# Will this change to a Trainium2 kernel pass its check?

The kernel runs 3 model parts in a row (w2v, aftf, olmo1) on the 8 cores of one Trainium2 chip. It is written with Tile and Bass and kept as a source tree under src/, which a build step joins into one file. The check builds it, runs it in the instruction-level simulator with the race detector on, and compares the outputs with a reference. The source before the change passes.

## The change

~~~diff
--- a/src/aftf/load.py
+++ b/src/aftf/load.py
@@ -3,17 +3,19 @@
 def vectors(K):
     nc, i, s = K.nc, K.ins, K.A["vec2_b"]
     for name, c, n in (("g_a", GA, 8), ("b_a", BA, 8), ("b_q", BQ, 1), ("b_k", BK, 1), ("b_v", BV, 1), ("g_m", GM, 8), ("b_m", BM, 8)):
-        nc.scalar.dma_start(out=s[:, c : c + n], in_=i["aftf_" + name][:].rearrange("(p k) -> p k", k=n))
-    nc.scalar.dma_start(out=s[:, BUP : BUP + 4], in_=i["aftf_b_mup"][:].rearrange("(j p) -> p j", p=128), allow_slow_non_contiguous=True)
-    nc.gpsimd.tensor_copy(K.A["vec2"][:, 0:39], s[:, 0:39])
-    nc.scalar.dma_start(out=K.A["bkrow"][:, :], in_=i["aftf_b_k"][:].unsqueeze(0))
+        nc.sync.dma_start(out=s[:, c : c + n], in_=i["aftf_" + name][:].rearrange("(p k) -> p k", k=n))
+    nc.sync.dma_start(out=s[:, BUP : BUP + 4], in_=i["aftf_b_mup"][:].rearrange("(j p) -> p j", p=128), allow_slow_non_contiguous=True)
+    nc.sync.dma_start(out=K.A["bkrow"][:, :], in_=i["aftf_b_k"][:].unsqueeze(0))
+def cast(K):
+    K.nc.gpsimd.tensor_copy(K.A["vec2"][:, 0:39], K.A["vec2_b"][:, 0:39])
 def biases(K):
     nc, i = K.nc, K.ins
-    nc.scalar.dma_start(out=K.A["bo2"][:, :], in_=i["aftf_b_o"][:].unsqueeze(0).broadcast_to([64, 1024]))
-    nc.scalar.dma_start(out=K.A["bd2"][:, :], in_=i["aftf_b_mdown"][:].unsqueeze(0).broadcast_to([64, 1024]))
+    nc.sync.dma_start(out=K.A["bo2"][:, :], in_=i["aftf_b_o"][:].unsqueeze(0).broadcast_to([64, 1024]))
+    nc.sync.dma_start(out=K.A["bd2"][:, :], in_=i["aftf_b_mdown"][:].unsqueeze(0).broadcast_to([64, 1024]))
+def positions(K):
+    return [blocked(K, "pos", "aftf_pos")]
 def early(K):
     return [
-        blocked(K, "pos", "aftf_pos"),
         *(folded(K, f"w{n}2", "aftf_w_" + n) for n in "kvq"),
         folded(K, "wup2", "aftf_w_mup"),
         blocked(K, "wdn2", "aftf_w_mdown"),
--- a/src/aftf/mix.py
+++ b/src/aftf/mix.py
@@ -1,4 +1,5 @@
 from src.aftf.config import BQ, BV
+from src.aftf.near import columns
 from src.common.section import section
 from src.common.types import ACTF, ALU, AX
 def project(K, s, bank, w, bias_row=None):
@@ -21,8 +22,7 @@
     nc = K.nc
     s.pe.wait(ready)
     for r in range(4):
-        cols = slice(128 * r, 512)
-        step = nc.tensor.matmul(K.A.bank(bank)[:, cols], lhsT=src[:, r, :], rhs=K.A["nearT"][:, r, cols], start=r == 0, stop=r == 3, skip_group_check=True)
+        step = nc.tensor.matmul(K.A.bank(bank)[:, 128 * r : 512], lhsT=src[:, r, :], rhs=K.A["nearT"][:, columns(r)], start=r == 0, stop=r == 3, skip_group_check=True)
     return s.pe.tick(step)
 def run(K):
     nc, a = K.nc, K.A
--- a/src/aftf/near.py
+++ b/src/aftf/near.py
@@ -1,5 +1,8 @@
 from src.common.section import section
 from src.common.types import ACTF, ALU, AX
+def columns(r):
+    start = (0, 512, 896, 1152)[r]
+    return slice(start, start + 512 - 128 * r)
 def run(K):
     nc, a = K.nc, K.A
     pos, nearT, m = a["pos"], a["nearT"], a["negmax"]
@@ -18,7 +21,7 @@
             for t in range(r, 4):
                 step = nc.tensor.transpose(ps[:, 128 * t : 128 * t + 128], pos[:, t, 128 * r : 128 * r + 128], a["ident"][:, :])
             s.dve.wait(s.pe.tick(step))
-            emptied.append(s.dve.tick(nc.vector.tensor_copy(nearT[:, r, 128 * r : 512], ps[:, 128 * r : 512])))
+            emptied.append(s.dve.tick(nc.vector.tensor_copy(nearT[:, columns(r)], ps[:, 128 * r : 512])))
         s.last(s.pe, pos, a["ident"])
         s.last(s.act, m)
         s.last(s.dve, nearT, a.pair[2])
--- a/src/aftf/plan.py
+++ b/src/aftf/plan.py
@@ -2,7 +2,7 @@
 KB = 1024
 PLAN = {
     "pos": (42 * KB, (128, 4, 512), BF16, 0, 9),
-    "nearT": (16 * KB, (128, 4, 512), BF16, 6, 10),
+    "nearT": (156 * KB + 256, (128, 1280), BF16, 0, 10),
     "wq2": (22 * KB, (128, 8, 128), BF16, 0, 10),
     "wk2": (24 * KB, (128, 8, 128), BF16, 0, 10),
     "wv2": (20 * KB, (128, 8, 128), BF16, 0, 10),
@@ -10,7 +10,7 @@
     "wdn2": (34 * KB, (128, 4, 1024), BF16, 0, 14),
     "wo2": (70 * KB, (128, 8, 1024), BF16, 8, 12),
     "x1_s": (123 * KB + 512, (128, 8, 64), BF16, 8, 10),
-    "x1_d": (135 * KB, (128, 8, 512), BF16, 0, 10),
+    "x1_d": (135 * KB, (128, 8, 512), BF16, 7, 10),
     "heT": (62 * KB, (128, 512), BF16, 10, 10),
     "hvT": (63 * KB, (128, 512), BF16, 10, 10),
     "sig": (64 * KB, (128, 512), BF16, 10, 10),
@@ -30,9 +30,9 @@
     "bo2": (199 * KB, (64, 1024), BF16, 5, 8),
     "bd2": (201 * KB, (64, 1024), BF16, 5, 15),
     "vec2": (197 * KB + 160, (128, 40), F32, 0, 15),
-    "vec2_b": (198 * KB, (128, 40), BF16, 0, 5),
+    "vec2_b": (198 * KB, (128, 40), BF16, 0, 7),
     "stg2": (197 * KB + 512, (128, 3, 16), F32, 4, 15),
-    "negmax": (198 * KB + 512, (128, 8), F32, 5, 10),
+    "negmax": (198 * KB + 512, (128, 8), F32, 0, 10),
     "bkrow": (198 * KB + 128, (1, 128), BF16, 0, 10),
 }
 
--- a/src/common/arena.py
+++ b/src/common/arena.py
@@ -17,7 +17,7 @@
         check(plan)
         base = nc.lookup_mloc(slab).addr
         self.t = {n: nc.alloc_sbuf_tensor_at(n, list(s), t, offset=base + o) for n, (o, s, t, _, _) in plan.items()}
-        for name, shape in (("y0_root", [1280, 1024]), ("y1_root", [512, 1024]), ("y2_root", [256, 2048])):
+        for name, shape in (("y0_root", [1280, 1024]), ("y1_root", [512, 1024]), ("y2_root0", [128, 2048]), ("y2_root1", [128, 2048])):
             self.t[name] = nc.dram_tensor(name, shape, BF16)
         self.pair = [nc.alloc_psum_tensor(f"pair{i}", [128, 2, 512], F32) for i in range(PAIRS)]
     def __getitem__(self, name):
--- a/src/common/project.py
+++ b/src/common/project.py
@@ -1,16 +1,22 @@
 from src.common import norms
 from src.common.section import section
 from src.common.types import ALU
-def run(K, p):
-    nc, a = K.nc, K.A
-    mix, w, x, z, T = a[p.mix], a[p.w], a[p.x], a[p.z], p.T
-    sc = a[p.scratch][0:T, p.row, :]
+def matmuls(K, p):
+    nc, a, T = K.nc, K.A, p.T
+    mix, w = a[p.mix], a[p.w]
     with section(K, "project_" + p.x) as s:
         for half in range(2):
+            for r in range(8):
+                cols = slice(512 * half, 512 * half + 512)
+                mm = nc.tensor.matmul(a.bank(p.bank + half)[0:T, :], lhsT=mix[:, r, :], rhs=w[:, r, cols], start=r == 0, stop=r == 7)
+            s.pe.tick(mm)
+        s.last(s.pe, mix, w, a.pair[p.bank // 2])
+def norm(K, p):
+    nc, a, T = K.nc, K.A, p.T
+    x, z, sc = a[p.x], a[p.z], a[p.scratch][0:T, p.row, :]
+    with section(K, "norm_" + p.x) as s:
+        for half in range(2):
             ps, cols = a.bank(p.bank + half), slice(512 * half, 512 * half + 512)
-            for r in range(8):
-                mm = nc.tensor.matmul(ps[0:T, :], lhsT=mix[:, r, :], rhs=w[:, r, cols], start=r == 0, stop=r == 7)
-            s.dve.wait(s.pe.tick(mm))
             s.dve.wait(s.dve.tick(nc.vector.tensor_tensor(out=x[:, cols], in0=x[:, cols], in1=ps[0:T, :], op=ALU.add)))
             ready = s.dve.tick(nc.vector.bn_stats(out=sc[:, 2 + 6 * half : 8 + 6 * half], in_=x[:, cols]))
         ready = norms.rstd(s, nc, sc, p.eps, a["power"][0:T, 0:1], norms.mean_var(s, nc, sc, ready))
@@ -18,7 +24,6 @@
         ready = s.dve.tick(norms.normalize(nc, z[0:T, :], x[:, :], sc))
         s.pool.wait(ready)
         s.pool.tick(nc.gpsimd.tensor_tensor(out=x[:, :], in0=x[:, :], in1=a[p.after][0:T, :], op=ALU.add))
-        s.last(s.pe, mix, w)
         s.last(s.dve, z, a.pair[p.bank // 2])
         s.last(s.pool, x, a[p.scratch], a["power"], a[p.after])
 def columns(K, p):
--- a/src/common/stores.py
+++ b/src/common/stores.py
@@ -5,8 +5,8 @@
         return [(rows(dst, first, step, 32 * rank, 32), src[32 * h : 32 * h + 32, :]) for h, (first, step) in enumerate(stripes)]
     exchange.to_root(K, dst, parts)
 def send_columns(K, dst, src):
-    exchange.to_root(K, dst, lambda rank: [(dst[:, 256 * rank : 256 * rank + 256].rearrange("(i p) n -> p i n", i=2), src[:, :, :])])
-def store(K, out, src):
+    exchange.to_root(K, dst, lambda rank: [(dst[:, 256 * rank : 256 * rank + 256], src[:, :])])
+def store(K, out, src, row=0):
     with K.tc.If(K.rank == 0):
-        K.nc.sync.dma_start(out=K.outs[out][:, :], in_=src[:, :])
+        K.nc.sync.dma_start(out=K.outs[out][row : row + src.shape[0], :], in_=src[:, :])
 
--- a/src/olmo1/down.py
+++ b/src/olmo1/down.py
@@ -5,23 +5,19 @@
     nc.gpsimd.memset(f[:, :], 0.0)
     nc.gpsimd.affine_select(out=f[:, :], in_=f[:, :], pattern=[[-1, 224]], compare_op=ALU.not_equal, fill=1.0, base=96, channel_multiplier=1)
     nc.gpsimd.tensor_copy(b[:, :], f[:, :])
-def run(K):
+def run(K, i):
     nc, a = K.nc, K.A
-    sel, res, y, dn = a["sel"], a["res3"], a["y3"], [a[f"dn{q}"] for q in range(4)]
-    with section(K, "down_olmo1") as s:
-        hid = [a[f"hid3_d{q}"] for q in range(4)]
-        out = [a.bank(4 + 2 * i)[:, 0:256] for i in range(2)]
-        for i in range(2):
-            for r in range(4):
-                nc.tensor.matmul(out[i], lhsT=sel[:, 96 - 32 * r : 224 - 32 * r], rhs=res[:, 4 * i + r, :], start=r == 0, stop=False)
+    sel, res, y, out = a["sel"], a["res3"], a[f"y3_{i}"], a.bank(4 + 2 * i)[:, 0:256]
+    with section(K, f"down_olmo1_{i}") as s:
+        for r in range(4):
+            nc.tensor.matmul(out, lhsT=sel[:, 96 - 32 * r : 224 - 32 * r], rhs=res[:, 4 * i + r, :], start=r == 0, stop=False)
         for j in range(8):
-            for i in range(2):
-                for r in range(8):
-                    c = 256 * (j % 2) + 128 * i
-                    step = nc.tensor.matmul(out[i], lhsT=hid[j // 2][:, r, c : c + 128], rhs=dn[j // 2][:, r, j % 2, :], start=False, stop=j == 7 and r == 7)
-                if j == 7:
-                    s.dve.wait(s.pe.tick(step))
-                    s.dve.tick(nc.vector.tensor_copy(y[:, i, :], out[i]))
-        s.last(s.pe, *hid, sel, res, *dn)
-        s.last(s.dve, y, a.pair[2], a.pair[3])
+            hid, dn, c = a[f"hid3_d{j // 2}"], a[f"dn{j // 2}"], 256 * (j % 2) + 128 * i
+            for r in range(8):
+                step = nc.tensor.matmul(out, lhsT=hid[:, r, c : c + 128], rhs=dn[:, r, j % 2, :], start=False, stop=j == 7 and r == 7)
+            s.last(s.pe, hid, dn)
+        s.dve.wait(s.pe.tick(step))
+        s.dve.tick(nc.vector.tensor_copy(y[:, :], out))
+        s.last(s.pe, sel, res)
+        s.last(s.dve, y, a.pair[2 + i])
 
--- a/src/olmo1/load.py
+++ b/src/olmo1/load.py
@@ -1,7 +1,8 @@
 def vectors(K):
     nc, s = K.nc, K.A["vec3_b"]
-    nc.scalar.dma_start(out=s[:, :].rearrange("p (h k) -> p h k", h=2), in_=K.ins["olmo1_g_m"][:].rearrange("(h p k) -> p h k", h=2, k=8))
-    nc.gpsimd.tensor_copy(K.A["vec3"][:, :], s[:, :])
+    nc.sync.dma_start(out=s[:, :].rearrange("p (h k) -> p h k", h=2), in_=K.ins["olmo1_g_m"][:].rearrange("(h p k) -> p h k", h=2, k=8))
+def cast(K):
+    K.nc.gpsimd.tensor_copy(K.A["vec3"][:, :], K.A["vec3_b"][:, :])
 def gate_up(K, q):
     c, loads = slice(256 * q, 256 * q + 256), []
     for w, src in (("gate", "w_gate"), ("upw", "w_up")):
--- a/src/olmo1/plan.py
+++ b/src/olmo1/plan.py
@@ -3,8 +3,8 @@
 GATE_AT = (0, 46, 86, 70)
 DOWN_AT = (26, 34, 181, 143)
 PLAN = {
-    **{f"gate{i}": (GATE_AT[i] * KB, (128, 2, 8, 256), BF16, (8, 9, 12, 13)[i], 16) for i in range(4)},
-    **{f"upw{i}": (GATE_AT[i] * KB + 8 * KB, (128, 2, 8, 256), BF16, (8, 9, 12, 13)[i], 16) for i in range(4)},
+    **{f"gate{i}": (GATE_AT[i] * KB, (128, 2, 8, 256), BF16, (2, 2, 12, 13)[i], 16) for i in range(4)},
+    **{f"upw{i}": (GATE_AT[i] * KB + 8 * KB, (128, 2, 8, 256), BF16, (2, 2, 12, 13)[i], 16) for i in range(4)},
     **{f"dn{i}": (DOWN_AT[i] * KB, (128, 8, 2, 256), BF16, (15, 15, 14, 14)[i], 17) for i in range(4)},
     "z3_s": (67 * KB, (128, 16, 32), BF16, 15, 16),
     "z3_d": (135 * KB, (128, 8, 512), BF16, 11, 16),
@@ -15,7 +15,7 @@
     **{f"hid3_d{q}": ((102 + 8 * q) * KB, (128, 8, 512), BF16, 16, 17) for q in range(4)},
     "sg0": (178 * KB, (128, 256), F32, 16, 16),
     "sg1": (179 * KB, (128, 256), F32, 16, 16),
-    "y3": (177 * KB, (128, 2, 256), BF16, 17, 17),
+    **{f"y3_{i}": (177 * KB + 512 * i, (128, 256), BF16, 17, 17) for i in range(2)},
     "y2c": (16 * KB, (32, 8, 256), BF16, 15, 17),
     "vec3": (197 * KB + 320, (128, 16), F32, 0, 15),
     "vec3_b": (197 * KB + 384, (128, 16), BF16, 0, 5),
--- a/src/schedule.py
+++ b/src/schedule.py
@@ -22,94 +22,104 @@
             stages(K)
 def stages(K):
     a, load_ = K.A, K.stream.issue
-    A, B, (C, D) = GROUP["A"], GROUP["B"], aftf_groups.STRIPES
+    A, B, (C, D), P = GROUP["A"], GROUP["B"], aftf_groups.STRIPES, aftf_groups.PROJECT
     load_(K, "first", load.first(K))
     load.vectors(K)
     load.biases(K)
+    load_(K, "heads", aftf_load.positions(K) + load.heads(K))
     consts.make(K)
-    with exchange.round_of(K, 9, "h0_d0", "h0_d1", "mixA_d", "mixB_d", "hA_d", "hB_d", "pA_d0", "pA_d1", "x1_d"):
+    with exchange.round_of(K, 7, "h0_d0", "h0_d1", "mixA_d", "mixB_d", "hA_d", "pA_d0", "pA_d1"):
         w2v_enter.run(K, 0)
-        load.cast(K)
+        load.cast(K, 0, 16)
         for b in range(2):
             project.columns(K, w2v_enter.COLUMNS[b])
             gather_rows(K, f"h0_d{b}", f"h0_s{b}")
             if b == 0:
                 w2v_enter.run(K, 1)
+        load.cast(K, 16, 39)
         load.residual(K)
+        near.run(K)
         qkv.run(K, 0)
         qkv.run(K, 1, load.second(K) + aftf_load.early(K))
+        aftf_load.vectors(K)
+        olmo1_load.vectors(K)
+        aftf_load.biases(K)
         both = attend.Attend(K, (w2v.A, w2v.B))
         attend.steps(K, both, 12)
         scatter(K, "mixA_d", "mixA_s")
-        aftf_load.vectors(K)
-        olmo1_load.vectors(K)
-        aftf_load.biases(K)
-        attend.steps(K, both, 3)
-        project.run(K, A)
-        attend.steps(K, both, 2)
+        attend.steps(K, both, 4)
+        project.matmuls(K, A)
+        project.norm(K, A)
         project.columns(K, A)
         gather_rows(K, "hA_d", "hA_s")
-        attend.steps(K, both, 4)
-        mlp.run(K, A, range(4))
+        attend.steps(K, both, 5)
+        mlp.run(K, A, range(4), loads=olmo1_load.gate_up(K, 0) + olmo1_load.gate_up(K, 1))
         mlp.run(K, A, downs=range(4), beside=both)
         scatter(K, "pA_d0", "pA_s0")
         mlp.run(K, A, downs=range(4, 8))
         scatter(K, "pA_d1", "pA_s1")
         scatter(K, "mixB_d", "mixB_s")
-        near.run(K)
+        aftf_load.cast(K)
+        olmo1_load.cast(K)
+    with exchange.round_of(K, 5, "x1_d", "hB_d", "mix2_d", "h2_d0", "h2_d1"):
         finish.run(K, A)
         enter.run(K, a["yA"])
-        load_(K, "olmo1_0", olmo1_load.gate_up(K, 0))
-        project.run(K, B)
+        project.matmuls(K, B)
         project.columns(K, aftf_groups.ENTER)
         gather_rows(K, "x1_d", "x1_s")
+        project.norm(K, B)
         project.columns(K, B)
         gather_rows(K, "hB_d", "hB_s")
         load_(K, "aftf_late", aftf_load.late(K))
-    mix.run(K)
-    mlp.run(K, B, range(4), loads=olmo1_load.gate_up(K, 1))
-    with exchange.round_of(K, 11, "y0_root", "mix2_d", "h2_d0", "h2_d1", "p2_0_d0", "p2_0_d1", "p2_1_d0", "p2_1_d1", "pB_d0", "pB_d1", "z3_d"):
+        mix.run(K)
         scatter(K, "mix2_d", "mix2_s")
-        mlp.run(K, B, downs=(0, 1, 2, 3))
-        project.run(K, aftf_groups.PROJECT)
-        mlp.run(K, B, downs=(4, 5))
+        mlp.run(K, B, range(3))
+        project.matmuls(K, P)
+        project.norm(K, P)
+        mlp.run(K, B, (3,))
         for p in (C, D):
             project.columns(K, p)
             gather_rows(K, p.hd, p.h)
-        mlp.run(K, B, downs=(6, 7))
-        mlp.run(K, C, range(4), range(4), loads=olmo1_load.gate_up(K, 2) + olmo1_load.gate_up(K, 3))
+        mlp.run(K, B, downs=(0, 1, 2, 3))
+    with exchange.round_of(K, 8, "y0_root", "p2_0_d0", "p2_0_d1", "p2_1_d0", "p2_1_d1", "pB_d0", "pB_d1", "z3_d"):
+        mlp.run(K, C, range(4), range(4), loads=olmo1_load.gate_up(K, 3))
         scatter(K, "p2_0_d0", "p2_0_s0")
         mlp.run(K, C, downs=range(4, 8))
         scatter(K, "p2_0_d1", "p2_0_s1")
         mlp.run(K, D, range(4))
         finish.run(K, C)
         olmo1_enter.run(K, a["y2"])
-        mlp.run(K, D, downs=range(2))
+        mlp.run(K, B, downs=(4, 5))
         olmo1_enter.columns(K)
         exchange.gather(K, a["z3_d"][:, :, :], a["z3_s"][:, :, :].rearrange("p c t -> p (c t)"))
+        mlp.run(K, B, downs=(6, 7))
         scatter(K, "pB_d0", "pB_s0")
         scatter(K, "pB_d1", "pB_s1")
-        mlp.run(K, D, downs=range(2, 8))
+        mlp.run(K, D, downs=range(8), loads=olmo1_load.gate_up(K, 2))
         scatter(K, "p2_1_d0", "p2_1_s0")
         scatter(K, "p2_1_d1", "p2_1_s1")
         stores.send_stripes(K, a["y0_root"], w2v.A.stripes, a["yA"])
+        gateup.quarter(K, 0)
         finish.run(K, B)
         finish.run(K, D)
-    with exchange.round_of(K, 8, "y0_root", "y1_root", "res3", "hid3_d0", "hid3_d1", "hid3_d2", "hid3_d3", "y2_root"):
+    with exchange.round_of(K, 9, "y0_root", "y1_root", "res3", "hid3_d0", "hid3_d1", "hid3_d2", "hid3_d3", "y2_root0", "y2_root1"):
         scatter(K, "res3", "y2c")
         down.selector(K)
         load_(K, "olmo1_4", olmo1_load.down(K, 0) + olmo1_load.down(K, 1) + olmo1_load.down(K, 2) + olmo1_load.down(K, 3))
         for q in range(4):
-            gateup.quarter(K, q)
+            if q:
+                gateup.quarter(K, q)
             exchange.gather(K, a[f"hid3_d{q}"][:, :, :], a[f"hid3_s{q}"][:, :, :].rearrange("p j t -> p (j t)"))
-            if q == 0:
+            if q == 1:
                 stores.send_stripes(K, a["y0_root"], w2v.B.stripes, a["yB"])
                 stores.send_stripes(K, a["y1_root"], ((0, 1), (256, 1)), a["y2"])
         stores.store(K, 0, a["y0_root"])
         stores.store(K, 1, a["y1_root"])
-        down.run(K)
-        stores.send_columns(K, a["y2_root"], a["y3"])
-    stores.store(K, 2, a["y2_root"])
+        for i in range(2):
+            down.run(K, i)
+            stores.send_columns(K, a[f"y2_root{i}"], a[f"y3_{i}"])
+    for i in range(2):
+        stores.store(K, 2, a[f"y2_root{i}"], 128 * i)
 def gather_rows(K, dst, src):
     exchange.gather(K, K.A[dst][:, :, :], K.A[src][:, :, :].rearrange("p k t -> p (k t)"))
 def scatter(K, dst, src):
--- a/src/w2v/load.py
+++ b/src/w2v/load.py
@@ -13,16 +13,18 @@
         t = K.A[f"x{g.name}b"]
         for h, (start, step) in enumerate(g.stripes):
             out.append((t, t[32 * h : 32 * h + 32, :], rows(x, start, step, K.rank * 32, 32)))
-    return out + [folded(K, f"w{n}1", "w2v_w_" + n) for n in "vkq"]
+    return out
+def heads(K):
+    return [folded(K, f"w{n}1", "w2v_w_" + n) for n in "vkq"]
 def second(K):
     return [blocked(K, "wo1", "w2v_w_o"), folded(K, "wup1", "w2v_w_up"), blocked(K, "wdn1", "w2v_w_down")]
 def vectors(K):
     nc, i, s = K.nc, K.ins, K.A["vec1_b"]
-    for name, c, n in (("g_a", GA, 8), ("b_a", BA, 8), ("b_q", BQ, 1), ("b_k", BK, 1), ("b_v", BV, 1), ("g_m", GM, 8), ("b_m", BM, 8)):
+    for name, c, n in (("g_a", GA, 8), ("b_a", BA, 8), ("b_v", BV, 1), ("b_k", BK, 1), ("b_q", BQ, 1), ("g_m", GM, 8), ("b_m", BM, 8)):
         nc.scalar.dma_start(out=s[:, c : c + n], in_=i["w2v_" + name][:].rearrange("(p k) -> p k", k=n))
     nc.scalar.dma_start(out=s[:, BUP : BUP + 4], in_=i["w2v_b_up"][:].rearrange("(j p) -> p j", p=128), allow_slow_non_contiguous=True)
-def cast(K):
-    K.nc.gpsimd.tensor_copy(K.A["vec1"][:, 0:39], K.A["vec1_b"][:, 0:39])
+def cast(K, c0, c1):
+    K.nc.gpsimd.tensor_copy(K.A["vec1"][:, c0:c1], K.A["vec1_b"][:, c0:c1])
 def biases(K):
     nc, i, a = K.nc, K.ins, K.A
     nc.scalar.dma_start(out=a["bo1"][:, :], in_=i["w2v_b_o"][:].unsqueeze(0).broadcast_to([96, 1024]))
--- a/src/w2v/plan.py
+++ b/src/w2v/plan.py
@@ -1,22 +1,22 @@
 from src.common.types import BF16, F32
 KB = 1024
 PLAN = {
-    **{f"xe{b}": ((155 + 2 * b) * KB, (80, 1024), BF16, 0, 0) for b in range(2)},
-    **{f"h0_s{b}": (159 * KB + 1280 * b, (128, 8, 80), BF16, 0, 1) for b in range(2)},
+    **{f"xe{b}": ((46 + 2 * b) * KB, (80, 1024), BF16, 0, 0) for b in range(2)},
+    **{f"h0_s{b}": (50 * KB + 1280 * b, (128, 8, 80), BF16, 0, 1) for b in range(2)},
     **{f"h0_d{b}": (10 * KB * b, (128, 8, 640), BF16, 0, 1) for b in range(2)},
     "wq1": (121 * KB, (128, 8, 128), BF16, 0, 1),
     "wk1": (123 * KB, (128, 8, 128), BF16, 0, 1),
     "wv1": (125 * KB, (128, 8, 128), BF16, 0, 1),
     "vT": (190 * KB, (128, 640), BF16, 1, 1),
-    "qA": (46 * KB, (128, 512), BF16, 1, 6),
-    "qB": (47 * KB, (128, 768), BF16, 1, 6),
-    "kT": (48 * KB + 512, (128, 1280), BF16, 1, 6),
-    "v": (51 * KB, (128, 10, 128), BF16, 1, 6),
-    "p0": (54 * KB, (128, 640), BF16, 2, 6),
-    "p1": (54 * KB + 1280, (128, 640), BF16, 2, 6),
-    "p2": (54 * KB + 2560, (128, 640), BF16, 2, 6),
-    "p3": (54 * KB + 3840, (128, 640), BF16, 2, 6),
-    **{f"pT{i}": ((0, 181)[i // 2] * KB + 4480 * (i % 2), (128, 5, 448), BF16, 2, 6) for i in range(4)},
+    "qA": (135 * KB, (128, 512), BF16, 1, 6),
+    "qB": (136 * KB, (128, 768), BF16, 1, 6),
+    "kT": (137 * KB + 512, (128, 1280), BF16, 1, 6),
+    "v": (140 * KB, (128, 10, 128), BF16, 1, 6),
+    "p0": (142 * KB + 512, (128, 640), BF16, 2, 6),
+    "p1": (142 * KB + 1792, (128, 640), BF16, 2, 6),
+    "p2": (142 * KB + 3072, (128, 640), BF16, 2, 6),
+    "p3": (142 * KB + 4352, (128, 640), BF16, 2, 6),
+    **{f"pT{i}": ((181 * KB, 147 * KB + 512)[i // 2] + 4480 * (i % 2), (128, 5, 448), BF16, 2, 6) for i in range(4)},
     "wo1": (70 * KB, (128, 8, 1024), BF16, 0, 7),
     "wup1": (86 * KB, (128, 8, 512), BF16, 0, 9),
     "wdn1": (94 * KB, (128, 4, 1024), BF16, 0, 11),
@@ -31,8 +31,8 @@
     "hA_s": (121 * KB, (128, 8, 64), BF16, 4, 6),
     "hB_s": (122 * KB, (128, 8, 96), BF16, 7, 9),
     "hA_d": (127 * KB, (128, 8, 512), BF16, 0, 6),
-    "hB_d": (143 * KB, (128, 8, 768), BF16, 0, 9),
-    "hidA": (155 * KB, (128, 4, 512), BF16, 6, 6),
+    "hB_d": (143 * KB, (128, 8, 768), BF16, 7, 9),
+    "hidA": (159 * KB, (128, 4, 512), BF16, 6, 6),
     "hidB": (159 * KB, (128, 4, 768), BF16, 9, 11),
     **{f"pA_s{h}": (165 * KB + 4096 * h, (128, 8, 256), BF16, 6, 8) for h in range(2)},
     **{f"pA_d{h}": (173 * KB + 4096 * h, (128, 8, 256), BF16, 0, 8) for h in range(2)},
@@ -40,7 +40,7 @@
     **{f"pB_d{h}": (143 * KB + 6144 * h, (128, 8, 384), BF16, 11, 13) for h in range(2)},
     "yA": (193 * KB, (64, 1024), BF16, 8, 10),
     "yB": (195 * KB, (96, 1024), BF16, 13, 14),
-    "vec1_b": (199 * KB, (128, 40), BF16, 0, 0),
+    "vec1_b": (199 * KB, (128, 40), BF16, 0, 1),
     "vec1": (197 * KB, (128, 40), F32, 0, 13),
     "bo1": (66 * KB, (96, 1024), BF16, 0, 1),
     "bd1": (68 * KB, (96, 1024), BF16, 0, 13),
~~~

## Review

The change moves tiles in the arena, splits exchange rounds and reorders loads. Which files make up src/, so that the arena code and the files that the schedule calls can be opened?

~~~text
$ wc -l src/*
    1 src/NAME
    3 src/aftf/config.py
   14 src/aftf/enter.py
   10 src/aftf/groups.py
   22 src/aftf/load.py
   57 src/aftf/mix.py
   24 src/aftf/near.py
   37 src/aftf/plan.py
  206 src/build.py
   28 src/common/arena.py
   15 src/common/consts.py
   21 src/common/context.py
   37 src/common/exchange.py
   16 src/common/finish.py
   58 src/common/mlp.py
   16 src/common/norms.py
   37 src/common/project.py
   40 src/common/section.py
   11 src/common/stores.py
   26 src/common/stream.py
    5 src/common/types.py
    6 src/main.py
    2 src/olmo1/config.py
   26 src/olmo1/down.py
   31 src/olmo1/enter.py
   22 src/olmo1/gateup.py
   15 src/olmo1/load.py
   22 src/olmo1/plan.py
  116 src/schedule.py
    8 src/shards.py
   98 src/w2v/attend.py
   22 src/w2v/config.py
   15 src/w2v/enter.py
   10 src/w2v/groups.py
   33 src/w2v/load.py
   51 src/w2v/plan.py
   45 src/w2v/qkv.py
 1206 total
~~~

What does check(plan) in src/common/arena.py verify about overlap of byte ranges and the two stage numbers, and what does bank return?

~~~text
$ cat -n src/common/arena.py | sed -n '1,28p'
1	from src.common.types import BF16, F32
2	SIZE = 207 * 1024
3	PAIRS = 4
4	def width(shape, dtype):
5	    n = 4 if dtype == F32 else 2
6	    for d in shape[1:]:
7	        n *= d
8	    return n
9	def check(plan):
10	    rows = [(o, o + width(s, t), a, b, n) for n, (o, s, t, a, b) in plan.items()]
11	    for i, (lo, hi, a, b, n) in enumerate(rows):
12	        assert hi <= SIZE and lo % 32 == 0, f"{n} ends at {hi}"
13	        for lo2, hi2, a2, b2, n2 in rows[:i]:
14	            assert hi <= lo2 or hi2 <= lo or b < a2 or b2 < a, f"{n} and {n2} share bytes in stages {max(a, a2)}..{min(b, b2)}"
15	class Arena:
16	    def __init__(self, nc, slab, plan):
17	        check(plan)
18	        base = nc.lookup_mloc(slab).addr
19	        self.t = {n: nc.alloc_sbuf_tensor_at(n, list(s), t, offset=base + o) for n, (o, s, t, _, _) in plan.items()}
20	        for name, shape in (("y0_root", [1280, 1024]), ("y1_root", [512, 1024]), ("y2_root", [256, 2048])):
21	            self.t[name] = nc.dram_tensor(name, shape, BF16)
22	        self.pair = [nc.alloc_psum_tensor(f"pair{i}", [128, 2, 512], F32) for i in range(PAIRS)]
23	    def __getitem__(self, name):
24	        return self.t[name]
25	    def bank(self, i):
26	        return self.pair[i // 2][:, i % 2, :]
27	    def half(self, i):
28	        return self.pair[i // 2][:, i % 2, :].bitcast(BF16)
~~~

For each pair of tiles, check asserts that the byte ranges or the declared stages are disjoint. Which tiles, offsets and stages does src/aftf/plan.py list before the change?

~~~text
$ cat -n src/aftf/plan.py | sed -n '1,37p'
1	from src.common.types import BF16, F32
2	KB = 1024
3	PLAN = {
4	    "pos": (42 * KB, (128, 4, 512), BF16, 0, 9),
5	    "nearT": (16 * KB, (128, 4, 512), BF16, 6, 10),
6	    "wq2": (22 * KB, (128, 8, 128), BF16, 0, 10),
7	    "wk2": (24 * KB, (128, 8, 128), BF16, 0, 10),
8	    "wv2": (20 * KB, (128, 8, 128), BF16, 0, 10),
9	    "wup2": (26 * KB, (128, 8, 512), BF16, 0, 14),
10	    "wdn2": (34 * KB, (128, 4, 1024), BF16, 0, 14),
11	    "wo2": (70 * KB, (128, 8, 1024), BF16, 8, 12),
12	    "x1_s": (123 * KB + 512, (128, 8, 64), BF16, 8, 10),
13	    "x1_d": (135 * KB, (128, 8, 512), BF16, 0, 10),
14	    "heT": (62 * KB, (128, 512), BF16, 10, 10),
15	    "hvT": (63 * KB, (128, 512), BF16, 10, 10),
16	    "sig": (64 * KB, (128, 512), BF16, 10, 10),
17	    "heN": (65 * KB, (128, 4, 128), BF16, 10, 10),
18	    "hvN": (66 * KB, (128, 4, 128), BF16, 10, 10),
19	    "rden": (114 * KB, (128, 512), F32, 10, 10),
20	    "mix2_s": (119 * KB, (128, 8, 64), BF16, 10, 12),
21	    "mix2_d": (120 * KB, (128, 8, 64), BF16, 10, 12),
22	    "xC": (110 * KB, (64, 1024), F32, 8, 15),
23	    "zg2": (205 * KB, (64, 1024), BF16, 8, 15),
24	    **{f"h2_s{h}": (124 * KB + 512 + 512 * h, (128, 8, 32), BF16, 12, 14) for h in range(2)},
25	    **{f"h2_d{h}": ((127 + 4 * h) * KB, (128, 8, 256), BF16, 10, 14) for h in range(2)},
26	    **{f"hid2_{h}": ((155 + 2 * h) * KB, (128, 4, 256), BF16, 14, 14) for h in range(2)},
27	    **{f"p2_{h}_s{j}": ((165 + 4 * h + 2 * j) * KB, (128, 8, 128), BF16, 14, 15) for h in range(2) for j in range(2)},
28	    **{f"p2_{h}_d{j}": ((173 + 4 * h + 2 * j) * KB, (128, 8, 128), BF16, 10, 15) for h in range(2) for j in range(2)},
29	    "y2": (42 * KB, (64, 1024), BF16, 15, 17),
30	    "bo2": (199 * KB, (64, 1024), BF16, 5, 8),
31	    "bd2": (201 * KB, (64, 1024), BF16, 5, 15),
32	    "vec2": (197 * KB + 160, (128, 40), F32, 0, 15),
33	    "vec2_b": (198 * KB, (128, 40), BF16, 0, 5),
34	    "stg2": (197 * KB + 512, (128, 3, 16), F32, 4, 15),
35	    "negmax": (198 * KB + 512, (128, 8), F32, 5, 10),
36	    "bkrow": (198 * KB + 128, (1, 128), BF16, 0, 10),
37	}
~~~

Which offsets and stages do the olmo1 tiles hold in src/olmo1/plan.py, including those that the diff does not show?

~~~text
$ cat -n src/olmo1/plan.py | sed -n '1,22p'
1	from src.common.types import BF16, F32
2	KB = 1024
3	GATE_AT = (0, 46, 86, 70)
4	DOWN_AT = (26, 34, 181, 143)
5	PLAN = {
6	    **{f"gate{i}": (GATE_AT[i] * KB, (128, 2, 8, 256), BF16, (8, 9, 12, 13)[i], 16) for i in range(4)},
7	    **{f"upw{i}": (GATE_AT[i] * KB + 8 * KB, (128, 2, 8, 256), BF16, (8, 9, 12, 13)[i], 16) for i in range(4)},
8	    **{f"dn{i}": (DOWN_AT[i] * KB, (128, 8, 2, 256), BF16, (15, 15, 14, 14)[i], 17) for i in range(4)},
9	    "z3_s": (67 * KB, (128, 16, 32), BF16, 15, 16),
10	    "z3_d": (135 * KB, (128, 8, 512), BF16, 11, 16),
11	    "sel": (44 * KB, (32, 224), BF16, 14, 17),
12	    "sel_f": (45 * KB, (32, 224), F32, 14, 14),
13	    "res3": (20 * KB, (32, 8, 256), BF16, 16, 17),
14	    **{f"hid3_s{q}": ((173 + q) * KB, (128, 2, 256), BF16, 16, 17) for q in range(4)},
15	    **{f"hid3_d{q}": ((102 + 8 * q) * KB, (128, 8, 512), BF16, 16, 17) for q in range(4)},
16	    "sg0": (178 * KB, (128, 256), F32, 16, 16),
17	    "sg1": (179 * KB, (128, 256), F32, 16, 16),
18	    "y3": (177 * KB, (128, 2, 256), BF16, 17, 17),
19	    "y2c": (16 * KB, (32, 8, 256), BF16, 15, 17),
20	    "vec3": (197 * KB + 320, (128, 16), F32, 0, 15),
21	    "vec3_b": (197 * KB + 384, (128, 16), BF16, 0, 5),
22	}
~~~

The plans place sg0 at 178 KB and sg1 at 179 KB, inside p2_1_d0 (177 to 179 KB) and p2_1_d1 (179 to 181 KB); the change runs gateup.quarter(K, 0) before finish.run(K, D). Which tiles and PSUM banks does quarter write and read in src/olmo1/gateup.py?

~~~text
$ cat -n src/olmo1/gateup.py | sed -n '1,22p'
1	from src.common.section import section
2	from src.common.types import ACTF, ALU
3	def quarter(K, q):
4	    nc, a = K.nc, K.A
5	    z, hid = a["z3_d"], a[f"hid3_s{q}"]
6	    names = (f"gate{q}", f"upw{q}")
7	    with section(K, f"gateup{q}") as s:
8	        for j in range(2):
9	            ps, sg = a.pair[(2 * q + j) % 4], a[f"sg{j}"]
10	            for i, w in enumerate(names):
11	                for c in range(16):
12	                    lhsT = a[w][:, c // 8, c % 8, 128 * j : 128 * j + 128]
13	                    step = nc.tensor.matmul(ps[:, i, 0:256], lhsT=lhsT, rhs=z[:, :, 32 * c : 32 * c + 32], start=c == 0, stop=c == 15)
14	                full = s.pe.tick(step)
15	                if i == 0:
16	                    s.act.wait(full)
17	                    ready = s.act.tick(nc.scalar.activation(out=sg[:, :], in_=ps[:, 0, 0:256], func=ACTF.Silu))
18	            s.dve.wait(full, ready)
19	            done = s.dve.tick(nc.vector.tensor_tensor(out=hid[:, j, :], in0=sg[:, :], in1=ps[:, 1, 0:256], op=ALU.mult))
20	            s.free(done, a.pair[(2 * q + j) % 4], sg)
21	        s.last(s.pe, z, *(a[w] for w in names))
22	        s.last(s.dve, hid)
~~~

The suspicion on sg0 and sg1 against p2_1_d0 and p2_1_d1 needs the reader's side as well. Which tiles does src/common/finish.py read for stripe D, and on which engine?

~~~text
$ cat -n src/common/finish.py | sed -n '1,16p'
1	from src.common.section import section
2	from src.common.types import ALU
3	def run(K, p):
4	    nc, a, T = K.nc, K.A, p.T
5	    x, y, rows = a[p.x], a[p.y], slice(p.at, p.at + T)
6	    with section(K, "finish_" + p.y) as s:
7	        for half in range(2):
8	            ps, cols = a.bank(p.bank + half), slice(512 * half, 512 * half + 512)
9	            pd = a[f"{p.pd}{half}"]
10	            for j in range(4):
11	                for r in range(8):
12	                    mm = nc.tensor.matmul(ps[rows, 128 * j : 128 * j + 128], lhsT=pd[:, r, T * j : T * j + T], rhs=a["ident"][:, :], start=r == 0, stop=r == 7)
13	            s.dve.wait(s.pe.tick(mm))
14	            s.dve.tick(nc.vector.tensor_tensor(out=y[rows, cols], in0=x[rows, cols], in1=ps[rows, :], op=ALU.add))
15	            s.last(s.pe, pd, a["ident"])
16	        s.last(s.dve, x, y, a.pair[p.bank // 2])
~~~

The reader's side of the overlap also depends on how a group names its tiles. How does src/aftf/groups.py set tiles and banks for C, D, ENTER and PROJECT?

~~~text
$ grep -rnE . src/aftf/groups.py
1:from types import SimpleNamespace
2:from src.aftf.config import BA, BM, BUP, EPS, GA, GM, MINE
3:ENTER = SimpleNamespace(T=MINE, at=0, z="zg2", h="x1_s", vec="vec2", gain=GA, bias=BA, bank=0)
4:PROJECT = SimpleNamespace(T=MINE, mix="mix2_d", w="wo2", x="xC", z="zg2", scratch="stg2", row=1, eps=EPS, after="bd2", bank=0)
5:def stripe(h):
6:    return SimpleNamespace(
7:        T=32, at=32 * h, z="zg2", h=f"h2_s{h}", vec="vec2", gain=GM, bias=BM, bank=2 * h, hd=f"h2_d{h}", wup="wup2", hid=f"hid2_{h}", bup=BUP,
8:        wdn="wdn2", ps=f"p2_{h}_s", pd=f"p2_{h}_d", x="xC", y="y2",
9:    )
10:STRIPES = (stripe(0), stripe(1))
~~~

Gateup.quarter writes sg0 and sg1 at line 17, and finish.run reads pd at line 12; p2_1_d0 spans 177 to 179 KB, so sg0 at 178 KB lies inside it. Which lines of docs/ describe the race detector, reads of memory that is another tensor's, and alias handling?

~~~text
$ grep -rnE 'overlap|another tensor|race detector|uninit|alias|stale' docs
(library or docs, not printed)
~~~

Which lines of docs/SKILL.md name tile_critical, alloc_sbuf_tensor_at, collective, NaN fill, or unwritten reads?

~~~text
$ grep -rnE 'tile_critical|alloc_sbuf_tensor|collective\(|NaN|unwritten|race|initiali' docs/SKILL.md
(library or docs, not printed)
~~~

SKILL.md line 168 points to programming-models/02-tile.md. Which lines of docs/trainium-docs/programming-models/02-tile.md treat tensors placed on the same address, critical sections and their order?

~~~text
$ grep -rnE 'share|same address|same bytes|done=|alloc_sbuf|by name|by address|collective|manual_schedule' docs/trainium-docs/programming-models/02-tile.md
(library or docs, not printed)
~~~

By 02-tile.md line 154, on critical sections with done=, tensors that alloc_sbuf_tensor_at put on shared bytes under different names count as aliases, and Tile orders the accesses to them outside a section's body and at its edges. Another possible hazard is the PSUM between project.matmuls(B) and project.norm(B), since ENTER has bank=0 (aftf/groups.py line 3): which bank has group B in src/w2v/groups.py?

~~~text
$ cat -n src/w2v/groups.py | sed -n '1,10p'
1	from types import SimpleNamespace
2	from src.w2v.config import A, B, EPS
3	from src.w2v.load import BM, BUP, GM
4	def names(g, bank):
5	    n = g.name
6	    return SimpleNamespace(
7	        T=g.mine, mix=f"mix{n}_d", w="wo1", x="x" + n, z="zg", h=f"h{n}_s", scratch="stg1", row="AB".index(n), vec="vec1", gain=GM, bias=BM, eps=EPS,
8	        after="bd1", bank=bank, hd=f"h{n}_d", wup="wup1", hid="hid" + n, bup=BUP, wdn="wdn1", ps=f"p{n}_s", pd=f"p{n}_d", y="y" + n, at=0,
9	    )
10	GROUP = {"A": names(A, 0), "B": names(B, 0)}
~~~

The bank of B and that of ENTER must be compared with what columns writes. Which banks and halves does project.columns use in src/common/project.py?

~~~text
$ cat -n src/common/project.py | sed -n '1,37p'
1	from src.common import norms
2	from src.common.section import section
3	from src.common.types import ALU
4	def run(K, p):
5	    nc, a = K.nc, K.A
6	    mix, w, x, z, T = a[p.mix], a[p.w], a[p.x], a[p.z], p.T
7	    sc = a[p.scratch][0:T, p.row, :]
8	    with section(K, "project_" + p.x) as s:
9	        for half in range(2):
10	            ps, cols = a.bank(p.bank + half), slice(512 * half, 512 * half + 512)
11	            for r in range(8):
12	                mm = nc.tensor.matmul(ps[0:T, :], lhsT=mix[:, r, :], rhs=w[:, r, cols], start=r == 0, stop=r == 7)
13	            s.dve.wait(s.pe.tick(mm))
14	            s.dve.wait(s.dve.tick(nc.vector.tensor_tensor(out=x[:, cols], in0=x[:, cols], in1=ps[0:T, :], op=ALU.add)))
15	            ready = s.dve.tick(nc.vector.bn_stats(out=sc[:, 2 + 6 * half : 8 + 6 * half], in_=x[:, cols]))
16	        ready = norms.rstd(s, nc, sc, p.eps, a["power"][0:T, 0:1], norms.mean_var(s, nc, sc, ready))
17	        s.dve.wait(ready)
18	        ready = s.dve.tick(norms.normalize(nc, z[0:T, :], x[:, :], sc))
19	        s.pool.wait(ready)
20	        s.pool.tick(nc.gpsimd.tensor_tensor(out=x[:, :], in0=x[:, :], in1=a[p.after][0:T, :], op=ALU.add))
21	        s.last(s.pe, mix, w)
22	        s.last(s.dve, z, a.pair[p.bank // 2])
23	        s.last(s.pool, x, a[p.scratch], a["power"], a[p.after])
24	def columns(K, p):
25	    nc, a, T = K.nc, K.A, p.T
26	    z, h, vec, ps = a[p.z], a[p.h], a[p.vec], a.half(p.bank + 2)
27	    with section(K, "columns_" + p.h) as s:
28	        for k in range(8):
29	            x = z[p.at : p.at + T, :].rearrange("p (f k) -> p f k", k=8)[:, :, k]
30	            step = nc.tensor.transpose(ps[:, T * k : T * k + T], x, a["ident"][p.at : p.at + T, p.at : p.at + T])
31	        s.dve.wait(s.pe.tick(step))
32	        for k in range(8):
33	            s1, s2 = vec[:, p.gain + k : p.gain + k + 1], vec[:, p.bias + k : p.bias + k + 1]
34	            step = nc.vector.tensor_scalar(out=h[:, k, :], in0=ps[:, T * k : T * k + T], scalar1=s1, scalar2=s2, op0=ALU.mult, op1=ALU.add)
35	        s.dve.tick(step)
36	        s.last(s.pe, z, a["ident"])
37	        s.last(s.dve, h, vec, a.pair[p.bank // 2 + 1])
~~~

B and ENTER have bank 0, but columns takes half(bank + 2), so banks 0 and 1 keep B's sums and that hazard closes. Does the check report that finish.run(K, D) reads bytes that sg0 or sg1 has taken?

## Verdict

1. The change moves tiles, regroups the rounds, splits project.run and calls gateup.quarter(K, 0) in the third round, after the scatters of p2_1_d0 and p2_1_d1 but before finish.run(K, D).
2. Before, schedule.py ran finish.run(K, D) and then quarter 0 in the next round, so D's sums were read first.
3. aftf/plan.py line 28 puts p2_1_d0 at 173 + 4 = 177 KB and p2_1_d1 at 179 KB; each is 8 x 128 x 2 bytes = 2 KB. olmo1/plan.py lines 16 and 17 put sg0 at 178 KB and sg1 at 179 KB; each is 256 x 4 bytes = 1 KB. Both lie inside the arrivals. arena.check passes, because for tiles on shared bytes it compares the declared stages (10 to 15 against 16), not the order of the calls.
4. gateup.py line 17 writes both with the scalar engine; finish.py line 12 then reads pd on the tensor engine. Outside a section's body and at its edges Tile orders such aliases (02-tile.md line 154, with done=), so likely no race, but order does not restore the bytes. This weighs most: likely a read of bytes that are now sg0's or sg1's. If the simulator kept no owner, NaN or wrong values would follow.
5. Closed: B's sums lie in banks 0 and 1, and columns uses bank 2 (project.py line 26). The y2_root halves store at rows 0 and 128.
6. Open: the queue order of the loads moved to nc.sync, which weighs less.

Forecast: bad read.

## The check

~~~text
tile_stack_w2v_aftf_olmo1.py: 35 modules, 1055 lines
E   concourse.bass_interp.WorkerFailure: Worker process crashed during simulation: 1 (exit code 1), 2 (exit code 1), 3 (exit code 1), 4 (exit code 1), 5 (exit code 1), 6 (exit code 1), 7 (exit code 1), 8 (exit code 1)
E   Worker 1 raised RuntimeError: Attempt to read data for sbuf tensor timed_kernel/p2_1_d0_187 (id: 100) accessed memory that's potentially conflicting with
E     - timed_kernel/sg0_222 (debug: Some(OpDebugInfo(OpDebugInfoData { op_name: None, tensorizer_id: None, filename: Some("tile_stack_w2v_aftf_olmo1.py"), lineno: Some(384), bass_funcname: Some("common_arena__Arena.__init__"), kernel_name: Some("test_tile_stack_w2v_aftf_olmo1:timed_kernel"), 
E    [len(self.mem_ids) = 141]
E   caused by RuntimeError: in instruction I-2673: OpDebugInfo(OpDebugInfoData { op_name: None, tensorizer_id: None, filename: Some("tile_stack_w2v_aftf_olmo1.py"), lineno: Some(460), bass_funcname: Some("common_finish__run"), kernel_name: Some("test_tile_stack_w2v_aftf_olmo1:timed_kernel/finish_y2"), 
E   (The other workers' errors are in this exception's `raised`, and on stderr.)
1 failed
~~~

## Finding the cause

The check reports that finish.run read p2_1_d0 where sg0 had written, as the overlap at 178 KB says. A place for sg0 and sg1 away from the arrivals is needed, and the arena also holds the constants. Which offsets does the PLAN in src/common/consts.py take?

~~~text
$ grep -rnE . src/common/consts.py
1:from src.common.types import ALU, BF16, F32
2:KB = 1024
3:PLAN = {
4:    "ident": (203 * KB, (128, 128), BF16, 0, 17),
5:    "power": (203 * KB + 256, (128, 8), F32, 0, 17),
6:    "ones": (204 * KB, (1, 512), BF16, 0, 17),
7:    "ident_f": (64 * KB + 512, (128, 128), F32, 0, 0),
8:}
9:def make(K):
10:    nc, f, b = K.nc, K.A["ident_f"], K.A["ident"]
11:    nc.gpsimd.memset(f[:, :], 0.0)
12:    nc.gpsimd.affine_select(out=f[:, :], in_=f[:, :], pattern=[[-1, 128]], compare_op=ALU.not_equal, fill=1.0, base=0, channel_multiplier=1)
13:    nc.gpsimd.tensor_copy(b[:, :], f[:, :])
14:    nc.gpsimd.memset(K.A["power"][:, :], -0.5)
15:    nc.gpsimd.memset(K.A["ones"][:, :], 1.0)
~~~

The plans read earlier show wk2 alone at 24 to 26 KB, with last stage 10 and wup2 from 26 KB. Which lines in src/ name wk2, sg0, sg1 or the p2_1 arrivals, so that every user of that range is known?

~~~text
$ grep -rnE 'wk2|w\{n\}2|"sg|sg\{|24 \* KB|p2_' src
src/olmo1/gateup.py:9:            ps, sg = a.pair[(2 * q + j) % 4], a[f"sg{j}"]
src/olmo1/plan.py:16:    "sg0": (178 * KB, (128, 256), F32, 16, 16),
src/olmo1/plan.py:17:    "sg1": (179 * KB, (128, 256), F32, 16, 16),
src/schedule.py:84:    with exchange.round_of(K, 8, "y0_root", "p2_0_d0", "p2_0_d1", "p2_1_d0", "p2_1_d1", "pB_d0", "pB_d1", "z3_d"):
src/schedule.py:86:        scatter(K, "p2_0_d0", "p2_0_s0")
src/schedule.py:88:        scatter(K, "p2_0_d1", "p2_0_s1")
src/schedule.py:99:        scatter(K, "p2_1_d0", "p2_1_s0")
src/schedule.py:100:        scatter(K, "p2_1_d1", "p2_1_s1")
src/aftf/mix.py:32:        k, full = project(K, s, 0, "wk2", a["bkrow"][:, :])
src/aftf/mix.py:55:        s.last(s.pe, a["x1_d"], a["wk2"], a["wv2"], a["wq2"], a["bkrow"], a["ones"], a["ident"], a["nearT"])
src/aftf/groups.py:8:        wdn="wdn2", ps=f"p2_{h}_s", pd=f"p2_{h}_d", x="xC", y="y2",
src/aftf/plan.py:7:    "wk2": (24 * KB, (128, 8, 128), BF16, 0, 10),
src/aftf/plan.py:24:    **{f"h2_s{h}": (124 * KB + 512 + 512 * h, (128, 8, 32), BF16, 12, 14) for h in range(2)},
src/aftf/plan.py:27:    **{f"p2_{h}_s{j}": ((165 + 4 * h + 2 * j) * KB, (128, 8, 128), BF16, 14, 15) for h in range(2) for j in range(2)},
src/aftf/plan.py:28:    **{f"p2_{h}_d{j}": ((173 + 4 * h + 2 * j) * KB, (128, 8, 128), BF16, 10, 15) for h in range(2) for j in range(2)},
src/aftf/load.py:19:        *(folded(K, f"w{n}2", "aftf_w_" + n) for n in "kvq"),
~~~

The earlier lines did not show how olmo1's entry uses memory between finish C and quarter 0. Which tiles does src/olmo1/enter.py write and read?

~~~text
$ cat -n src/olmo1/enter.py | sed -n '1,31p'
1	from src.common import norms
2	from src.common.section import section
3	from src.common.types import ALU
4	from src.olmo1.config import EPS
5	def run(K, y):
6	    nc, a = K.nc, K.A
7	    sc, z, x = a["stg2"][0:32, 2, :], a["zg2"], y[0:32, :]
8	    with section(K, "enter_olmo1") as s:
9	        ready = norms.mean_var(s, nc, sc, norms.stats(s, nc, x, sc))
10	        s.dve.wait(norms.rstd(s, nc, sc, EPS, a["power"][0:32, 0:1], ready))
11	        s.dve.tick(norms.normalize(nc, z[0:32, :], x, sc))
12	        s.last(s.dve, y, z, a["stg2"])
13	        s.last(s.pool, a["power"])
14	def columns(K):
15	    nc, a = K.nc, K.A
16	    z, z3, vec, ps = a["zg2"], a["z3_s"], a["vec3"], a.half(2)
17	    with section(K, "columns_olmo1") as s:
18	        for k in range(8):
19	            x = z[0:32, :].rearrange("p (f k) -> p f k", k=8)[:, :, k]
20	            step = nc.tensor.transpose(ps[:, 32 * k : 32 * k + 32], x, a["ident"][0:32, 0:32])
21	        s.dve.wait(s.pe.tick(step))
22	        for c in range(16):
23	            src = ps[:, 32 * (c % 8) : 32 * (c % 8) + 32]
24	            step = nc.vector.tensor_scalar(out=z3[:, c, :], in0=src, scalar1=vec[:, c : c + 1], scalar2=None, op0=ALU.mult)
25	        s.dve.tick(step)
26	        for h in range(2):
27	            step = nc.vector.tensor_copy(a["y2c"][:, 4 * h : 4 * h + 4, :].rearrange("p s n -> p (s n)"), a["y2"][0:32, :])
28	        s.dve.tick(step)
29	        s.last(s.pe, z, a["ident"])
30	        s.last(s.dve, vec, a["y2"], a["y2c"])
31	        s.free((s.dve, 1), z3, a.pair[1])
~~~

The message of worker 1 names I-2673 and sg0. Do the other workers in check.log name the same pair of tensors, or a second pair that would need its own cure?

~~~text
$ grep -rnE 'Attempt to read|conflicting|timed_kernel/[a-z0-9_]+ \(debug' check.log
33:RuntimeError: Attempt to read data for sbuf tensor timed_kernel/p2_1_d0_187 (id: 100) accessed memory that's potentially conflicting with
53:RuntimeError: Attempt to read data for sbuf tensor timed_kernel/p2_1_d0_187 (id: 100) accessed memory that's potentially conflicting with
73:RuntimeError: Attempt to read data for sbuf tensor timed_kernel/p2_1_d0_187 (id: 100) accessed memory that's potentially conflicting with
93:RuntimeError: Attempt to read data for sbuf tensor timed_kernel/p2_1_d0_187 (id: 100) accessed memory that's potentially conflicting with
113:RuntimeError: Attempt to read data for sbuf tensor timed_kernel/p2_1_d0_187 (id: 100) accessed memory that's potentially conflicting with
133:RuntimeError: Attempt to read data for sbuf tensor timed_kernel/p2_1_d0_187 (id: 100) accessed memory that's potentially conflicting with
153:RuntimeError: Attempt to read data for sbuf tensor timed_kernel/p2_1_d0_187 (id: 100) accessed memory that's potentially conflicting with
173:RuntimeError: Attempt to read data for sbuf tensor timed_kernel/p2_1_d0_187 (id: 100) accessed memory that's potentially conflicting with
190:E   Worker 1 raised RuntimeError: Attempt to read data for sbuf tensor timed_kernel/p2_1_d0_187 (id: 100) accessed memory that's potentially conflicting with
191:E     - timed_kernel/sg0_222 (debug: Some(OpDebugInfo(OpDebugInfoData { op_name: None, tensorizer_id: None, filename: Some("tile_stack_w2v_aftf_olmo1.py"), lineno: Some(384), bass_funcname: Some("common_arena__Arena.__init__"), kernel_name: Some("test_tile_stack_w2v_aftf_olmo1:tim
~~~

The present src/aftf/mix.py has to show when wk2 is last used, since its bytes are the candidate for sg0 and sg1. At which lines does mix.run read wk2, and on which engine?

~~~text
$ cat -n src/aftf/mix.py | sed -n '1,57p'
1	from src.aftf.config import BQ, BV
2	from src.aftf.near import columns
3	from src.common.section import section
4	from src.common.types import ACTF, ALU, AX
5	def project(K, s, bank, w, bias_row=None):
6	    nc, a = K.nc, K.A
7	    x = a["x1_d"][:, :, :].rearrange("p r (k h i) -> p k h r i", k=8, h=2)
8	    ps = a.bank(bank)
9	    if bias_row is not None:
10	        nc.tensor.matmul(ps, lhsT=bias_row, rhs=a["ones"][:, :], start=True, stop=False)
11	    for k in range(8):
12	        step = nc.tensor.matmul(ps, lhsT=a[w][:, k, :], rhs=x[:, k], start=k == 0 and bias_row is None, stop=k == 7)
13	    return ps, s.pe.tick(step)
14	def flip(K, s, ps, src, dst, ready):
15	    nc = K.nc
16	    s.pe.wait(ready)
17	    for r in range(4):
18	        step = nc.tensor.transpose(ps[:, 128 * r : 128 * r + 128], src[:, 128 * r : 128 * r + 128], K.A["ident"][:, :])
19	    s.dve.wait(s.pe.tick(step))
20	    return s.dve.tick(nc.vector.tensor_copy(dst[:, :, :], ps.rearrange("p (r f) -> p r f", r=4)))
21	def weigh(K, s, bank, src, ready):
22	    nc = K.nc
23	    s.pe.wait(ready)
24	    for r in range(4):
25	        step = nc.tensor.matmul(K.A.bank(bank)[:, 128 * r : 512], lhsT=src[:, r, :], rhs=K.A["nearT"][:, columns(r)], start=r == 0, stop=r == 3, skip_group_check=True)
26	    return s.pe.tick(step)
27	def run(K):
28	    nc, a = K.nc, K.A
29	    vec, m = a["vec2"], a["negmax"]
30	    heT, hvT, sig, heN, hvN, rden = (a[n] for n in ("heT", "hvT", "sig", "heN", "hvN", "rden"))
31	    with section(K, "mix") as s:
32	        k, full = project(K, s, 0, "wk2", a["bkrow"][:, :])
33	        s.dve.wait(full)
34	        top = s.dve.tick(nc.vector.tensor_reduce(out=m[:, 4:5], in_=k, axis=AX.X, op=ALU.max, negate=True))
35	        s.act.wait(top)
36	        heavy = s.act.tick(nc.scalar.activation(out=heT[:, :], in_=k, func=ACTF.Exp, bias=m[:, 4:5], scale=1.0))
37	        v, full = project(K, s, 1, "wv2")
38	        s.dve.wait(full, heavy)
39	        both = s.dve.tick(nc.vector.scalar_tensor_tensor(out=hvT[:, :], in0=v, scalar=vec[:, BV : BV + 1], in1=heT[:, :], op0=ALU.add, op1=ALU.mult))
40	        he = flip(K, s, a.half(3)[:, 0:512], heT, heN, heavy)
41	        q, full = project(K, s, 2, "wq2")
42	        s.act.wait(full)
43	        gate = s.act.tick(nc.scalar.activation(out=sig[:, :], in_=q, func=ACTF.Sigmoid, bias=vec[:, BQ : BQ + 1], scale=1.0))
44	        hv = flip(K, s, a.half(0)[:, 0:512], hvT, hvN, both)
45	        s.dve.wait(weigh(K, s, 4, heN, he))
46	        part = s.dve.tick(nc.vector.reciprocal(rden[:, :], a.bank(4)))
47	        s.dve.wait(weigh(K, s, 5, hvN, hv), part)
48	        part = s.dve.tick(nc.vector.tensor_tensor(out=rden[:, :], in0=rden[:, :], in1=a.bank(5), op=ALU.mult))
49	        s.dve.wait(part, gate)
50	        dst = a["mix2_s"][:, :, :].rearrange("p s (h i) -> p h s i", h=2)
51	        for h in range(2):
52	            two = lambda t: t[:, 256 * h : 256 * h + 256].rearrange("p (s i) -> p s i", i=32)
53	            step = nc.vector.tensor_tensor(out=dst[:, h], in0=two(rden), in1=two(sig), op=ALU.mult)
54	        s.dve.tick(step)
55	        s.last(s.pe, a["x1_d"], a["wk2"], a["wv2"], a["wq2"], a["bkrow"], a["ones"], a["ident"], a["nearT"])
56	        s.last(s.dve, heT, hvT, sig, heN, hvN, rden, a["mix2_s"], vec, m, *a.pair[0:3])
57	        s.last(s.act, heT, sig, vec, m, a.pair[1])
~~~

The listing names p2_1_d0 in every read message, and sg0 on line 191, under worker 1; it shows no second pair; mix.py line 32 gives wk2's read and line 55 its release, both ahead of quarter 0. consts.py has ident_f at 64.5 to 65 KB and its other tiles between 203 and 205 KB. Does the kernel pass with sg0 and sg1 on wk2's bytes, 24 to 26 KB?

The message names a read of p2_1_d0 in finish.run that meets bytes of sg0. In src/schedule.py the change put gateup.quarter(K, 0) after the scatters of p2_1_d0 and p2_1_d1 (lines 99 and 100) and before finish.run(K, D). Quarter 0 writes sg0 and sg1 (gateup.py line 17) at 178 and 179 KB, 256 x 4 bytes = 1 KB each; p2_1_d0 spans 177 to 179 KB and p2_1_d1 spans 179 to 181 KB. In that order sg0 takes half of p2_1_d0's bytes before finish.run (line 12) reads them. The arena check saw no overlap, since src/olmo1/plan.py still declares sg0 and sg1 from stage 16. The bytes from 24 to 26 KB belong to wk2, last listed in mix.run, and to no later tile of the four plans.

~~~diff
--- a/src/olmo1/plan.py
+++ b/src/olmo1/plan.py
@@ -13,8 +13,8 @@
     "res3": (20 * KB, (32, 8, 256), BF16, 16, 17),
     **{f"hid3_s{q}": ((173 + q) * KB, (128, 2, 256), BF16, 16, 17) for q in range(4)},
     **{f"hid3_d{q}": ((102 + 8 * q) * KB, (128, 8, 512), BF16, 16, 17) for q in range(4)},
-    "sg0": (178 * KB, (128, 256), F32, 16, 16),
-    "sg1": (179 * KB, (128, 256), F32, 16, 16),
+    "sg0": (24 * KB, (128, 256), F32, 15, 16),
+    "sg1": (25 * KB, (128, 256), F32, 15, 16),
     **{f"y3_{i}": (177 * KB + 512 * i, (128, 256), BF16, 17, 17) for i in range(2)},
     "y2c": (16 * KB, (32, 8, 256), BF16, 15, 17),
     "vec3": (197 * KB + 320, (128, 16), F32, 0, 15),
~~~

The kernel likely passes: sg0 and sg1 lie on wk2's bytes, which mix.run used up in the second round, the arena check accepts stages 15 to 16 there, and finish.run for stripe D finds its sums unharmed while quarter 0 stays ahead of it.

~~~text
tile_stack_w2v_aftf_olmo1.py: 35 modules, 1055 lines
Relative error of output 0 in the simulator: 3.563e-03
Relative error of output 1 in the simulator: 4.766e-03
Relative error of output 2 in the simulator: 5.773e-03
1 passed
~~~

## Why

In src/schedule.py the change put gateup.quarter(K, 0) after the scatters of p2_1_d0 and p2_1_d1 and before finish.run(K, D). Quarter 0 writes sg0, at 178 KB in src/olmo1/plan.py, inside p2_1_d0 (177 to 179 KB), so finish.run met bytes last written through sg0, and the check named that pair. The arena check accepted the plan because sg0 was still declared from stage 16, after p2_1_d0's last stage, 15. Moving only sg0 and sg1, to 24 and 25 KB with stages 15 to 16, gave a pass. sg1 likewise lay on p2_1_d1, but the runs do not isolate that pair.

Here sg0 on p2_1_d0's bytes held in the source before the change, with quarter 0 after finish.run(K, D), and failed with quarter 0 before it; with sg0 and sg1 on other bytes, the earlier quarter 0 held too.

Read before the verdict: src/common/arena.py:1-28, src/aftf/plan.py:1-37, src/olmo1/plan.py:1-22, src/olmo1/gateup.py:1-22, src/common/finish.py:1-16, src/w2v/groups.py:1-10, src/common/project.py:1-37.
